# Will this change to a Trainium2 kernel pass its check?

The kernel runs 3 model parts in a row (sana, mpt1b, qwenmoe) on the 8 cores of one Trainium2 chip. It is written with Tile and Bass and kept as a source tree under src/, which a build step joins into one file. The check builds it, runs it in the instruction-level simulator with the race detector on, and compares the outputs with a reference. The source before the change passes.

## The change

~~~diff
--- a/src/mpt1b/order.py
+++ b/src/mpt1b/order.py
@@ -19,6 +19,8 @@
             ln_in.turn(k, i + 1)
         qkv.values(k, i)
         qkv.turn(k, i)
+        if i == 0:
+            ln_mid.put_means(k)
         if i:
             attend.mix(k, i - 1)
     ln_mid.scale_weight(k, 2)
--- a/src/sana/order.py
+++ b/src/sana/order.py
@@ -71,7 +71,7 @@
     mix.attend(k, 3)
     mix.turn(k, 3)
     ln_mid.put_means(k)
-    alibi.make(k)
+    next_mid.share_means(k)
 def mlp(k):
     acts.use(k, acts.GELU)
     pe.warm(k, 26, 4)
@@ -100,12 +100,11 @@
     pe.warm(k, 8, 4)
     up.step(k, 3)
     up.turn(k, 3)
-    next_mid.share_means(k)
+    alibi.make(k)
     acts.use(k, acts.LOG_EXP)
     pe.warm(k, 24, 4)
     down.step(k, 0)
     pe.warm(k, 10, 4)
     for t in range(1, 4):
         down.step(k, t)
-    next_mid.put_means(k)
 
--- a/src/sana/plan.py
+++ b/src/sana/plan.py
@@ -35,7 +35,7 @@
     "midws": ("work", 34432, (P, 19), F32),
     "midwm": ("work", 34528, (P, 19), F32),
     "midwb": ("work", 34624, (P, 19), F32),
-    "bcol": ("work", 35488, (P, CHUNKS), BF),
+    "bcol": ("work", 30208, (P, CHUNKS), BF),
     "kt": ("work", 0, (P, TILES, HEAD_COLS), BF),
     "vt": ("work", 2304, (P, TILES, HEAD_COLS), BF),
     "qs": ("work", 4608, (P, 2, HEAD_COLS), BF),
~~~

## Review

The diff moves put_means, share_means and alibi.make between phases and moves bcol to work offset 30208. Where are these names, and the midw tiles beside them in the plan hunk, defined and used across src/?

~~~text
$ grep -rnE 'put_means|share_means|alibi\.|bcol|midw|next_mid' src
src/mpt1b/ln_mid.py:8:def share_means(k):
src/mpt1b/ln_mid.py:10:    ln_cols.share_means(k, NORM, "m.wo")
src/mpt1b/ln_mid.py:11:def put_means(k):
src/mpt1b/ln_mid.py:12:    ln_cols.put_means(k, NORM, "m.wo")
src/mpt1b/plan.py:28:    "mmidws": ("work", 34976, (P, CHUNKS), F32),
src/mpt1b/plan.py:29:    "mmidwm": ("work", 35040, (P, CHUNKS), F32),
src/mpt1b/plan.py:30:    "mmidwb": ("work", 35104, (P, CHUNKS), F32),
src/mpt1b/plan.py:31:    "mmidwg": ("work", 35168, (P, 8, CHUNKS), F32),
src/sana/ln_mid.py:10:def share_means(k):
src/sana/ln_mid.py:14:    ln_cols.share_means(k, NORM, "sana.wo", "bo")
src/sana/ln_mid.py:15:def put_means(k):
src/sana/ln_mid.py:17:    ln_cols.put_means(k, NORM, "sana.wo")
src/sana/ln_mid.py:18:    bias = b["midwm"][:, 18:19]
src/sana/order.py:3:from src.mpt1b import ln_mid as next_mid
src/sana/order.py:47:            ln_mid.share_means(k)
src/sana/order.py:51:            alibi.load(k, t - 2)
src/sana/order.py:73:    ln_mid.put_means(k)
src/sana/order.py:74:    alibi.make(k)
src/sana/order.py:103:    next_mid.share_means(k)
src/sana/order.py:110:    next_mid.put_means(k)
src/sana/plan.py:34:    "midwg": ("work", 33824, (P, 8, 19), F32),
src/sana/plan.py:35:    "midws": ("work", 34432, (P, 19), F32),
src/sana/plan.py:36:    "midwm": ("work", 34528, (P, 19), F32),
src/sana/plan.py:37:    "midwb": ("work", 34624, (P, 19), F32),
src/sana/plan.py:38:    "bcol": ("work", 35488, (P, CHUNKS), BF),
src/sana/up.py:16:    nc.vector.tensor_copy(b["bcol"][:], b["cols"][:, B_M : B_M + CHUNKS]).then_inc(k.sem("bcol"), 1)
src/sana/up.py:17:    nc.tensor.wait_ge(k.sem("bcol"), 1)
src/sana/up.py:22:    pairs = [(b["bcol"][:, c : c + 1].to_broadcast([P, P]), w[:, c, :]) for c in range(CHUNKS)]
src/schedule.py:31:        alibi.table(k)
src/common/ln_cols.py:18:def share_means(k, s, weight, rows=None):
src/common/ln_cols.py:26:def put_means(k, s, weight):
~~~

The grep showed bcol written and read in src/sana/up.py lines 16 to 22 and the mmidw tiles at work 34976 to 35168 in src/mpt1b/plan.py. What are the tiles in src/sana/plan.py around offset 30208, and how long are they?

~~~text
$ cat -n src/sana/plan.py | sed -n '1,75p'
1	import concourse.bass as bass
2	from src.common.kit import BF, F32, P
3	from src.common.stream import wide
4	from src.sana.config import BROW, CHUNKS, COLS, DIM, HEAD_COLS, ONES, REPEATED, TILES
5	CORE = ("core_a", "core_b", "hbm")
6	SHARDS = {
7	    "sana_w_o": (None, CORE), "sana_b_o": (CORE,),
8	    "sana_w_mup": (None, CORE), "sana_b_mup": (CORE,), "sana_w_mdown": (None, CORE), "sana_b_mdown": (CORE,),
9	}
10	BUFFERS = {
11	    "x": ("c", 0, (P, TILES, DIM), BF),
12	    "h": ("a", 0, (P, TILES, CHUNKS, P), BF),
13	    "mixT": ("b", 0, (P, TILES, CHUNKS, P), BF),
14	    "h2T": ("a", 0, (P, TILES, CHUNKS, P), BF),
15	    "hidT": ("b", 0, (P, TILES, CHUNKS, P), BF),
16	    **{f"y0_{t}": ("c", 4480 * t, (P, 8, COLS), BF) for t in range(TILES)},
17	    "brow": ("keep", 1408, (1, BROW), BF),
18	    "bo": ("keep", 2560, (P, COLS), BF),
19	    "xres": ("keep", 4832, (P, TILES, COLS), BF),
20	    "x1": ("keep", 7072, (P, TILES, COLS), F32),
21	    "lnst": ("keep", 11552, (P, TILES, 5, 6), F32),
22	    "lnmv": ("keep", 12032, (P, TILES, 2), F32),
23	    "lntmp": ("keep", 12064, (P, TILES), F32),
24	    "lnr": ("keep", 12096, (P, TILES), F32),
25	    "midst": ("keep", 12128, (P, TILES, 1, 6), F32),
26	    "midgot": ("keep", 12224, (P, TILES, 8, 6), F32),
27	    "midmv": ("keep", 12992, (P, TILES, 2), F32),
28	    "midtmp": ("keep", 13024, (P, TILES), F32),
29	    "midr": ("keep", 13056, (P, TILES), F32),
30	    "midmean": ("keep", 1024, (P, TILES), F32),
31	    "mid0": ("keep", 1056, (P, TILES), F32),
32	    "bvec": ("work", 30464, (P, COLS), F32),
33	    "ut": ("work", 31584, (P, 2, COLS), F32),
34	    "midwg": ("work", 33824, (P, 8, 19), F32),
35	    "midws": ("work", 34432, (P, 19), F32),
36	    "midwm": ("work", 34528, (P, 19), F32),
37	    "midwb": ("work", 34624, (P, 19), F32),
38	    "bcol": ("work", 35488, (P, CHUNKS), BF),
39	    "kt": ("work", 0, (P, TILES, HEAD_COLS), BF),
40	    "vt": ("work", 2304, (P, TILES, HEAD_COLS), BF),
41	    "qs": ("work", 4608, (P, 2, HEAD_COLS), BF),
42	    "qT": ("work", 5760, (P, 3, TILES * P), BF),
43	    "saug": ("work", 8832, (P, 3, 132), BF),
44	    "den": ("work", 9632, (P, 2, 3, 4), F32),
45	    "rec": ("work", 9728, (P, 2, 3, 4), F32),
46	    "ms": ("work", 9824, (P, 2, HEAD_COLS), BF),
47	    "mixO": ("work", 10976, (P, TILES, 256), BF),
48	    "mixR": ("work", 13024, (32, TILES, P), BF),
49	    "zs": ("work", 14048, (P, 2, HEAD_COLS), BF),
50	    "h2O": ("work", 15200, (P, TILES, 256), BF),
51	    "h2R": ("work", 17248, (32, TILES, P), BF),
52	    "hs": ("work", 18272, (P, 2, HEAD_COLS), BF),
53	    "hidO": ("work", 19424, (P, TILES, 256), BF),
54	    "hidR": ("work", 21472, (32, TILES, P), BF),
55	    "ys": ("work", 22496, (P, TILES, COLS), BF),
56	}
57	def first_column(engine, core):
58	    first = core * HEAD_COLS - ((core + 1) >> 3) * REPEATED
59	    return engine.snap(first.with_bounds(min_val=0, max_val=DIM - HEAD_COLS))
60	def _heads(k, source, bias):
61	    def parts(slot):
62	        cols = bass.ds(k.head0, HEAD_COLS)
63	        rows = source[0:2176, cols].rearrange("(k p) c -> p k c", p=P)
64	        last = [(slot[0:ONES, 17, :], source[2176:DIM, cols]), (slot[ONES : ONES + 1, 17, :], bias[cols].unsqueeze(0))]
65	        return [(slot[:, 0:17, :], rows), *last]
66	    return parts
67	def clear_chunks(k):
68	    v, b = k.nc.vector, k.buf
69	    for name in ("sana.wk", "sana.wv", "sana.wq"):
70	        v.memset(b[name][ONES:P, 17, :], 0.0)
71	    v.memset(b["sana.wo"][0:REPEATED, 14, :], 0.0)
72	    for name in ("sana.wup", "sana.wdown"):
73	        v.memset(b[name][96:P, 17, :], 0.0)
74	    v.memset(b["h"][ONES:P, :, 17, :], 0.0).then_inc(k.sem("chunks"), 1)
75	    v.wait_ge(k.sem("chunks"), 1)
~~~

The same grep pointed to src/common/ln_cols.py lines 18 and 26 for share_means and put_means. Which engines, queues, semaphores and tiles do they use?

~~~text
$ cat -n src/common/ln_cols.py | sed -n '1,75p'
1	from dataclasses import dataclass
2	from src.common.consts import EPS
3	from src.common.exchange import arrival, gather_rows
4	from src.common.kit import ALU, AX
5	from src.common.norm import inverse_root_on_pool, stats
6	from src.common.outbox import turn_out
7	@dataclass(frozen=True)
8	class ColumnNorm:
9	    tag: str
10	    tiles: int
11	    sums: int
12	    means: int
13	    gains: int
14	    cols: int
15	    width: int
16	    flips: tuple
17	    blocks: tuple
18	def share_means(k, s, weight, rows=None):
19	    nc, b, sem = k.nc, k.buf, k.sem("mid_w")
20	    sums, chunks = b[s.tag + "ws"], b[weight].shape[1]
21	    nc.vector.tensor_reduce(sums[:, 0:chunks], b[weight][:, :, 0 : s.cols], AX.X, ALU.add).then_inc(sem, 1)
22	    if rows is not None:
23	        nc.vector.tensor_reduce(sums[:, chunks : chunks + 1], b[rows][:], AX.X, ALU.add).then_inc(sem, 1)
24	    nc.gpsimd.wait_ge(sem, s.sums + (1 if rows is None else 2))
25	    gather_rows(k, b[s.tag + "wg"][:], sums[:], arrival(k, s.tag + "w", 0))
26	def put_means(k, s, weight):
27	    nc, b, sem = k.nc, k.buf, k.sem("mid_m")
28	    mean, back, w = b[s.tag + "wm"], b[s.tag + "wb"], b[weight]
29	    chunks = w.shape[1]
30	    high, low = w[:, :, s.cols], w[:, :, s.cols + 1]
31	    nc.vector.wait_ge(arrival(k, s.tag + "w", 0), 16)
32	    nc.vector.tensor_reduce(back[:], b[s.tag + "wg"][:].rearrange("p r c -> p c r"), AX.X, ALU.add).then_inc(sem, 1)
33	    nc.vector.wait_ge(sem, s.means + 1)
34	    nc.vector.tensor_scalar(mean[:], back[:], 1.0 / s.width, None, ALU.mult).then_inc(sem, 1)
35	    nc.vector.wait_ge(sem, s.means + 2)
36	    nc.vector.tensor_copy(high, mean[:, 0:chunks]).then_inc(sem, 1)
37	    nc.vector.wait_ge(sem, s.means + 3)
38	    nc.vector.tensor_copy(back[:, 0:chunks], high).then_inc(sem, 1)
39	    nc.vector.wait_ge(sem, s.means + 4)
40	    nc.vector.tensor_tensor(low, mean[:, 0:chunks], back[:, 0:chunks], op=ALU.subtract).then_inc(sem, 1)
41	def center(k, s, i, n, acc, before, first, x1, z):
42	    nc, b = k.nc, k.buf
43	    mean = b[s.tag + "mean"][:, i : i + 1]
44	    nc.vector.wait_ge(k.full[n % 4], n // 4 + 1)
45	    nc.vector.tensor_reduce(mean, acc[:, s.cols : s.cols + 2], AX.X, ALU.add).then_inc(k.sem("mid_c"), 1)
46	    nc.vector.tensor_tensor(x1, acc[:, 0 : s.cols], before, op=ALU.add).then_inc(k.free[n % 4], 1)
47	    if i >= 2:
48	        m = s.flips[i - 2]
49	        nc.vector.wait_ge(k.full[4 + m % 3], m // 3 + 1)
50	    nc.vector.wait_ge(k.sem("mid_c"), s.tiles + i + 1)
51	    nc.vector.wait_ge(k.free[n % 4], n // 4 + 1)
52	    nc.vector.tensor_scalar(z[:, i % 2, 0 : s.cols], x1, mean, first, ALU.subtract, ALU.subtract).then_inc(k.sem("mid_z"), 1)
53	def share(k, s, i, x1):
54	    nc, b, sem = k.nc, k.buf, k.sem("mid_s")
55	    stats(nc, b[s.tag + "st"][:, i], x1, s.cols).then_inc(sem, 1)
56	    nc.gpsimd.wait_ge(sem, s.tiles + i + 1)
57	    gather_rows(k, b[s.tag + "got"][:, i], b[s.tag + "st"][:, i, 0, :], arrival(k, s.tag, i))
58	def turn(k, s, i, z, main, rest=None):
59	    nc, m = k.nc, s.flips[i]
60	    nc.tensor.wait_ge(k.sem("mid_z"), s.tiles + i + 1)
61	    bank = turn_out(k, m, z[:, i % 2, :], s.blocks)
62	    nc.scalar.wait_ge(k.full[4 + m % 3], m // 3 + 1)
63	    last = nc.scalar.copy(main, bank[:, 0:256])
64	    if rest is not None:
65	        last = nc.scalar.copy(rest, bank[0 : s.blocks[2], 256:384])
66	    last.then_inc(k.free[4 + m % 3], 1)
67	    nc.gpsimd.wait_ge(k.free[4 + m % 3], m // 3 + 1)
68	def root(k, s, i):
69	    nc, b, v = k.nc, k.buf, k.sem("mid_v")
70	    mv, square = b[s.tag + "mv"], b[s.tag + "tmp"][:, i : i + 1]
71	    nc.vector.wait_ge(arrival(k, s.tag, i), 16)
72	    nc.vector.bn_aggr(mv[:, i, :], b[s.tag + "got"][:, i].rearrange("p r s -> p (r s)")).then_inc(v, 1)
73	    nc.vector.wait_ge(v, 2 * (s.tiles + i) + 1)
74	    nc.vector.tensor_scalar(square, mv[:, i, 1:2], EPS[0], None, ALU.add).then_inc(v, 1)
75	    nc.gpsimd.wait_ge(v, 2 * (s.tiles + i) + 2)
~~~

The grep put the moved calls at src/sana/order.py lines 74 to 110. In what order do the phases of this file issue the calls around them?

~~~text
$ cat -n src/sana/order.py | sed -n '28,107p'
28	    stream.issue(k, loads[3:])
29	def attention(k):
30	    acts.use(k, acts.LOG_EXP)
31	    state.clear(k)
32	    ln_mid.clear(k)
33	    up.clear(k)
34	    ln_in.measure(k, 0)
35	    consts.cast_tables(k)
36	    ln_in.normalize(k, 0)
37	    consts.turn_vectors(k, 0)
38	    ln_in.turn(k, 0)
39	    ln_in.measure(k, 1)
40	    pe.warm(k, 20, 1)
41	    for t in range(4):
42	        project.keys(k, t)
43	        if t < 3:
44	            ln_in.normalize(k, t + 1)
45	            ln_in.turn(k, t + 1)
46	        if t == 2:
47	            ln_mid.share_means(k)
48	        if t < 2:
49	            ln_in.measure(k, t + 2)
50	        else:
51	            alibi.load(k, t - 2)
52	        project.values(k, t)
53	    consts.turn_vectors(k, 1)
54	    up.prepare(k)
55	    k.nc.gpsimd.wait_ge(k.sem("door"), 16)
56	    project.query(k, 0)
57	    state.gather(k)
58	    project.query(k, 1)
59	    project.turn_query(k, 0)
60	    mix.attend(k, 0)
61	    project.query(k, 2)
62	    mix.turn(k, 0)
63	    project.turn_query(k, 1)
64	    mix.attend(k, 1)
65	    project.query(k, 3)
66	    mix.turn(k, 1)
67	    project.turn_query(k, 2)
68	    mix.attend(k, 2)
69	    project.turn_query(k, 3)
70	    mix.turn(k, 2)
71	    mix.attend(k, 3)
72	    mix.turn(k, 3)
73	    ln_mid.put_means(k)
74	    alibi.make(k)
75	def mlp(k):
76	    acts.use(k, acts.GELU)
77	    pe.warm(k, 26, 4)
78	    out.step(k, 0)
79	    out.step(k, 1)
80	    ln_mid.turn(k, 0)
81	    out.share(k, 0)
82	    out.step(k, 2)
83	    ln_mid.turn(k, 1)
84	    out.share(k, 1)
85	    out.step(k, 3)
86	    ln_mid.turn(k, 2)
87	    out.share(k, 2)
88	    ln_mid.turn(k, 3)
89	    out.share(k, 3)
90	    ln_mid.root(k, 0)
91	    up.step(k, 0)
92	    ln_mid.root(k, 1)
93	    up.step(k, 1)
94	    up.turn(k, 0)
95	    ln_mid.root(k, 2)
96	    up.turn(k, 1)
97	    up.step(k, 2)
98	    ln_mid.root(k, 3)
99	    up.turn(k, 2)
100	    pe.warm(k, 8, 4)
101	    up.step(k, 3)
102	    up.turn(k, 3)
103	    next_mid.share_means(k)
104	    acts.use(k, acts.LOG_EXP)
105	    pe.warm(k, 24, 4)
106	    down.step(k, 0)
107	    pe.warm(k, 10, 4)
~~~

The plan of sana places bvec at 30464 and no other sana work tile at 30208; share_means increments mid_w on the vector engine, and put_means waits for the arrival there. Which tiles does src/ place in the work region?

~~~text
$ grep -rnE '"work"|WORK|"keep", *[0-9]+|"wt|"ali|CHUNKS =|COLS =' src
src/mpt1b/config.py:3:CHUNKS = 16
src/mpt1b/config.py:4:COLS = 256
src/mpt1b/alibi.py:16:    nc.vector.tensor_scalar(b["m.neg"][:], b["m.slope"][:], -1.0, None, ALU.mult).then_inc(k.sem("alibi"), 1)
src/mpt1b/alibi.py:17:    nc.vector.wait_ge(k.sem("alibi"), 1)
src/mpt1b/alibi.py:20:        nc.vector.scalar_tensor_tensor(b["m.alibi"][:, h, :], gap, b["m.neg"][:, h : h + 1], mask, ALU.mult, ALU.add).then_inc(k.sem("alibi"), 1)
src/mpt1b/plan.py:14:    "m.res": ("keep", 4832, (P, TILES, COLS), BF),
src/mpt1b/plan.py:15:    "m.x1": ("keep", 7072, (P, TILES, COLS), F32),
src/mpt1b/plan.py:16:    "m.alibi": ("keep", 13120, (P, 2, 384), F32),
src/mpt1b/plan.py:17:    "m.slope": ("keep", 16192, (P, 2), BF),
src/mpt1b/plan.py:18:    "m.neg": ("keep", 17472, (P, 2), F32),
src/mpt1b/plan.py:19:    "mmidst": ("keep", 16224, (P, TILES, 1, 6), F32),
src/mpt1b/plan.py:20:    "mmidgot": ("keep", 16320, (P, TILES, 8, 6), F32),
src/mpt1b/plan.py:21:    "mlnst": ("keep", 16896, (P, TILES, 4, 6), F32),
src/mpt1b/plan.py:22:    "mlnmv": ("keep", 17184, (P, TILES, 2), F32),
src/mpt1b/plan.py:23:    "mlntmp": ("keep", 17216, (P, TILES), F32),
src/mpt1b/plan.py:24:    "mlnr": ("keep", 17248, (P, TILES), F32),
src/mpt1b/plan.py:25:    "mmidmv": ("keep", 17280, (P, TILES, 2), F32),
src/mpt1b/plan.py:26:    "mmidtmp": ("keep", 17312, (P, TILES), F32),
src/mpt1b/plan.py:27:    "mmidr": ("keep", 17344, (P, TILES), F32),
src/mpt1b/plan.py:28:    "mmidws": ("work", 34976, (P, CHUNKS), F32),
src/mpt1b/plan.py:29:    "mmidwm": ("work", 35040, (P, CHUNKS), F32),
src/mpt1b/plan.py:30:    "mmidwb": ("work", 35104, (P, CHUNKS), F32),
src/mpt1b/plan.py:31:    "mmidwg": ("work", 35168, (P, 8, CHUNKS), F32),
src/mpt1b/plan.py:32:    "mmidmean": ("work", 35680, (P, TILES), F32),
src/mpt1b/plan.py:33:    "m.max": ("keep", 17376, (P, 6), F32),
src/mpt1b/plan.py:34:    "m.sum": ("keep", 17408, (P, 6), F32),
src/mpt1b/plan.py:35:    "m.inv": ("keep", 17440, (P, 6), F32),
src/mpt1b/plan.py:36:    "m.qkT": ("work", 0, (P, 4, TILES * P), BF),
src/mpt1b/plan.py:37:    "m.v": ("work", 3072, (P, TILES, COLS), BF),
src/mpt1b/plan.py:38:    "m.s": ("work", 4608, (P, 2, 384), F32),
src/mpt1b/plan.py:39:    "m.p": ("work", 7680, (P, 2, 384), BF),
src/mpt1b/plan.py:40:    "m.pT": ("work", 9216, (P, 2, 384), BF),
src/mpt1b/plan.py:41:    "m.mixO": ("work", 10976, (P, TILES, COLS), BF),
src/mpt1b/plan.py:42:    "m.zs": ("work", 14048, (P, 2, COLS), BF),
src/mpt1b/plan.py:43:    "m.h2O": ("work", 15200, (P, TILES, COLS), BF),
src/mpt1b/plan.py:44:    "m.z": ("work", 24736, (P, 2, DIM), BF),
src/mpt1b/plan.py:45:    "m.gap": ("work", 24736, (P, 2, 384), F32),
src/mpt1b/plan.py:46:    "m.qk": ("work", 32928, (P, 2, 512), BF),
src/mpt1b/plan.py:53:    "m.ys": ("work", 12512, (P, TILES, COLS), BF),
src/mpt1b/plan.py:54:    "m.hid": ("work", 32928, (P, 2, 512), BF),
(123 lines in all)
~~~

The first grep showed next_mid.share_means at src/mpt1b/ln_mid.py line 8 passing the weight m.wo. Which sums and means offsets does its NORM carry, and what guards m.wo before the reduce?

~~~text
$ cat -n src/mpt1b/ln_mid.py | sed -n '1,40p'
1	from src.common import ln_cols
2	from src.common.exchange import arrival, gather_rows
3	from src.common.stream import filled
4	from src.mpt1b.config import COLS, DIM, F_MID, G_M
5	from src.sana.config import CHUNKS as CHUNKS0
6	from src.sana.config import TILES as TILES0
7	NORM = ln_cols.ColumnNorm("mmid", TILES0, 2, 5, CHUNKS0, COLS, DIM, F_MID, (128, 128))
8	def share_means(k):
9	    k.nc.vector.wait_ge(filled(k, "m.wo"), 16)
10	    ln_cols.share_means(k, NORM, "m.wo")
11	def put_means(k):
12	    ln_cols.put_means(k, NORM, "m.wo")
13	def share(k, i):
14	    ln_cols.share(k, NORM, i, k.buf["m.x1"][:, i, :])
15	def root(k, i):
16	    ln_cols.root(k, NORM, i)
17	def turn(k, i):
18	    b = k.buf
19	    ln_cols.turn(k, NORM, i, b["m.zs"], b["m.h2O"][:, i, :])
20	    gather_rows(k, b["m.h2T"][:, i].rearrange("p (r g) f -> p r (g f)", g=2), b["m.h2O"][:, i, :], arrival(k, "mh2", i))
21	def scale_weight(k, j):
22	    k.nc.vector.wait_ge(filled(k, f"m.up{j}"), 16)
23	    ln_cols.scale_weight(k, k.nc.vector, [k.buf[f"m.up{j}"][:, c, :] for c in range(4)], G_M + 4 * j)
~~~

The first grep placed bcol's write and reads in src/sana/up.py lines 16 to 22. What orders them, and when does the last read run?

~~~text
$ cat -n src/sana/up.py | sed -n '1,60p'
1	from src.common import ln_cols
2	from src.common.arena import SIDE
3	from src.common.exchange import arrival
4	from src.common.kit import ACT, ALU, P
5	from src.common.outbox import post, turn_out
6	from src.common.pe import chain
7	from src.common.stream import filled
8	from src.sana.config import B_M, B_UP, BIAS, BLOCKS, BROW_PARTS, CHUNKS, COLS, F_UP, G_M, UP
9	from src.sana.dense import product
10	from src.sana.plan import COL_PARTS, COL_RESTS
11	def clear(k):
12	    k.nc.vector.memset(k.buf["hidR"][:], 0.0)
13	def prepare(k):
14	    nc, b, w = k.nc, k.buf, k.buf["sana.wup"]
15	    nc.vector.wait_ge(k.free[SIDE], BIAS)
16	    nc.vector.tensor_copy(b["bcol"][:], b["cols"][:, B_M : B_M + CHUNKS]).then_inc(k.sem("bcol"), 1)
17	    nc.tensor.wait_ge(k.sem("bcol"), 1)
18	    nc.tensor.wait_ge(filled(k, "sana.wup"), 16 * COL_PARTS)
19	    nc.tensor.wait_ge(k.sem("rest.sana.wup"), 16 * COL_RESTS)
20	    nc.tensor.wait_ge(k.sem("brow"), 16 * BROW_PARTS)
21	    nc.tensor.wait_ge(k.free[SIDE], BIAS)
22	    pairs = [(b["bcol"][:, c : c + 1].to_broadcast([P, P]), w[:, c, :]) for c in range(CHUNKS)]
23	    pairs.append((b["ones"][0:1, :], b["brow"][0:1, B_UP : B_UP + COLS]))
24	    chain(nc, k.bank[SIDE][:, 0:COLS], pairs).then_inc(k.full[SIDE], 1)
25	    nc.scalar.wait_ge(k.full[SIDE], BIAS + 1)
26	    nc.scalar.copy(b["bvec"][:], k.bank[SIDE][:, 0:COLS]).then_inc(k.free[SIDE], 1)
27	    nc.gpsimd.wait_ge(k.full[SIDE], BIAS + 1)
28	    ln_cols.scale_weight(k, nc.gpsimd, [w[:, c, :] for c in range(CHUNKS)], G_M)
29	def step(k, t):
30	    nc, b, n = k.nc, k.buf, UP + t
31	    if t == 0:
32	        nc.tensor.wait_ge(k.sem("mid_g"), CHUNKS)
33	    nc.tensor.wait_ge(arrival(k, "h2", t), 32)
34	    acc = product(k, n, t, "h2T", "sana.wup", COL_PARTS)
35	    ut = b["ut"][:, t % 2, :]
36	    nc.vector.wait_ge(k.sem("mid_p"), t + 1)
37	    if t >= 2:
38	        nc.vector.wait_ge(k.sem("up_h"), t - 1)
39	    nc.vector.wait_ge(k.full[n % 4], n // 4 + 1)
40	    nc.vector.scalar_tensor_tensor(ut, acc, b["midr"][:, t : t + 1], b["bvec"][:], ALU.mult, ALU.add).then_inc(k.free[n % 4], 1)
41	    if t >= 2:
42	        m = F_UP[t - 2]
43	        nc.scalar.wait_ge(k.full[4 + m % 3], m // 3 + 1)
44	    nc.scalar.wait_ge(k.free[n % 4], n // 4 + 1)
45	    nc.scalar.activation(b["hs"][:, t % 2, 0:COLS], ut, ACT.Gelu_apprx_tanh).then_inc(k.sem("up_h"), 1)
46	def turn(k, t):
47	    nc, b = k.nc, k.buf
48	    m = F_UP[t]
49	    nc.tensor.wait_ge(k.sem("up_h"), t + 1)
50	    bank = turn_out(k, m, b["hs"][:, t % 2, :], BLOCKS)
51	    nc.vector.wait_ge(k.full[4 + m % 3], m // 3 + 1)
52	    nc.vector.tensor_copy(b["hidO"][:, t, :], bank[:, 0:256])
53	    nc.vector.tensor_copy(b["hidR"][0:24, t, :], bank[0:24, 256:384]).then_inc(k.free[4 + m % 3], 1)
54	    nc.gpsimd.wait_ge(k.free[4 + m % 3], m // 3 + 1)
55	    post(k, b["hidT"], b["hidO"], b["hidR"], "hid", t)
~~~

The cut list gave m.z from work 24736 and mmidws to mmidmean at 34976 to 35680, with the old bcol at 35488 between the start of mmidwg and mmidmean; next_mid waits for filled m.wo. Which further tiles does src/ place in work?

~~~text
$ grep -rnE '"work",? [0-9]{5}|"work"[^,]|m\.wo|sana\.(wo|wup|wdown)"(:|,)|wide\(|"cols"|^CHUNKS =|^DIM =' src
src/mpt1b/ln_mid.py:9:    k.nc.vector.wait_ge(filled(k, "m.wo"), 16)
src/mpt1b/ln_mid.py:10:    ln_cols.share_means(k, NORM, "m.wo")
src/mpt1b/ln_mid.py:12:    ln_cols.put_means(k, NORM, "m.wo")
src/mpt1b/config.py:2:DIM = 2048
src/mpt1b/config.py:3:CHUNKS = 16
src/mpt1b/plan.py:28:    "mmidws": ("work", 34976, (P, CHUNKS), F32),
src/mpt1b/plan.py:29:    "mmidwm": ("work", 35040, (P, CHUNKS), F32),
src/mpt1b/plan.py:30:    "mmidwb": ("work", 35104, (P, CHUNKS), F32),
src/mpt1b/plan.py:31:    "mmidwg": ("work", 35168, (P, 8, CHUNKS), F32),
src/mpt1b/plan.py:32:    "mmidmean": ("work", 35680, (P, TILES), F32),
src/mpt1b/plan.py:41:    "m.mixO": ("work", 10976, (P, TILES, COLS), BF),
src/mpt1b/plan.py:42:    "m.zs": ("work", 14048, (P, 2, COLS), BF),
src/mpt1b/plan.py:43:    "m.h2O": ("work", 15200, (P, TILES, COLS), BF),
src/mpt1b/plan.py:44:    "m.z": ("work", 24736, (P, 2, DIM), BF),
src/mpt1b/plan.py:45:    "m.gap": ("work", 24736, (P, 2, 384), F32),
src/mpt1b/plan.py:46:    "m.qk": ("work", 32928, (P, 2, 512), BF),
src/mpt1b/plan.py:53:    "m.ys": ("work", 12512, (P, TILES, COLS), BF),
src/mpt1b/plan.py:54:    "m.hid": ("work", 32928, (P, 2, 512), BF),
src/mpt1b/plan.py:55:    "m.hidT": ("work", 16736, (P, TILES, 8, P), BF),
src/mpt1b/plan.py:71:    places = (narrow(6), narrow(7), ("work", 24736), narrow(0))
src/mpt1b/out.py:14:    chain(nc, acc, [(b["m.mixT"][:, i, c, :], b["m.wo"][:, c, :]) for c in range(CHUNKS)]).then_inc(k.full[n % 4], 1)
src/qwenmoe/config.py:2:DIM = 2048
src/qwenmoe/config.py:3:CHUNKS = 16
src/qwenmoe/rows.py:50:    gain = b["cols"][:, G_A : G_A + CHUNKS].unsqueeze(2).to_broadcast([P, CHUNKS, TOKENS])
src/qwenmoe/plan.py:23:    "q.s": ("work", 10240, (TOKENS, 4, 2, 64), F32),
src/qwenmoe/plan.py:26:    "q.qm": ("work", 22880, (P, 2, TOKENS, TOKENS), BF),
src/sana/down.py:10:    acc = product(k, n, t, "hidT", "sana.wdown", COL_PARTS, B_DOWN)
src/sana/ln_mid.py:14:    ln_cols.share_means(k, NORM, "sana.wo", "bo")
src/sana/config.py:2:DIM = 2240
src/sana/config.py:3:CHUNKS = 18
src/sana/plan.py:32:    "bvec": ("work", 30464, (P, COLS), F32),
src/sana/plan.py:33:    "ut": ("work", 31584, (P, 2, COLS), F32),
src/sana/plan.py:34:    "midwg": ("work", 33824, (P, 8, 19), F32),
src/sana/plan.py:35:    "midws": ("work", 34432, (P, 19), F32),
src/sana/plan.py:36:    "midwm": ("work", 34528, (P, 19), F32),
src/sana/plan.py:37:    "midwb": ("work", 34624, (P, 19), F32),
src/sana/plan.py:38:    "bcol": ("work", 35488, (P, CHUNKS), BF),
src/sana/plan.py:47:    "mixO": ("work", 10976, (P, TILES, 256), BF),
src/sana/plan.py:48:    "mixR": ("work", 13024, (32, TILES, P), BF),
src/sana/plan.py:49:    "zs": ("work", 14048, (P, 2, HEAD_COLS), BF),
(66 lines in all)
~~~

The list, itself cut at 40 of 66 lines, showed a places tuple in src/mpt1b/plan.py line 71 that uses work 24736, and m.wo without its slot. Where are m.wo and the weights loaded, and which of them can reach 30208?

~~~text
$ cat -n src/mpt1b/plan.py | sed -n '34,100p'
34	    "m.sum": ("keep", 17408, (P, 6), F32),
35	    "m.inv": ("keep", 17440, (P, 6), F32),
36	    "m.qkT": ("work", 0, (P, 4, TILES * P), BF),
37	    "m.v": ("work", 3072, (P, TILES, COLS), BF),
38	    "m.s": ("work", 4608, (P, 2, 384), F32),
39	    "m.p": ("work", 7680, (P, 2, 384), BF),
40	    "m.pT": ("work", 9216, (P, 2, 384), BF),
41	    "m.mixO": ("work", 10976, (P, TILES, COLS), BF),
42	    "m.zs": ("work", 14048, (P, 2, COLS), BF),
43	    "m.h2O": ("work", 15200, (P, TILES, COLS), BF),
44	    "m.z": ("work", 24736, (P, 2, DIM), BF),
45	    "m.gap": ("work", 24736, (P, 2, 384), F32),
46	    "m.qk": ("work", 32928, (P, 2, 512), BF),
47	}
48	MLP_BUFFERS = {
49	    "m.part": ("b", 0, (P, TILES, DIM), BF),
50	    "m.got": ("ring", NARROW, (P, 2, 8, COLS), BF),
51	    "m.y1_0": ("a", 0, (P, 8, COLS), BF),
52	    "m.y1_1": ("a", 4096, (P, 8, COLS), BF),
53	    "m.ys": ("work", 12512, (P, TILES, COLS), BF),
54	    "m.hid": ("work", 32928, (P, 2, 512), BF),
55	    "m.hidT": ("work", 16736, (P, TILES, 8, P), BF),
56	    "m.y1_2": ("a", 8192, (P, 8, COLS), BF),
57	}
58	def _chunks(source):
59	    return lambda slot: [(slot[:, :, 0 : source.shape[1]], source.rearrange("(c p) n -> p c n", p=P))]
60	def _pieces(source, n):
61	    width = DIM // n
62	    rows = source.rearrange("(c p) n -> p c n", p=P)
63	    return lambda slot: [(slot[:, :, width * j : width * (j + 1)], rows[:, :, width * j : width * (j + 1)]) for j in range(n)]
64	def loads(k):
65	    i, square, more, w = k.ins, (CHUNKS, COLS), (CHUNKS, COLS + 2), k.ins["mpt1b_w_up"]
66	    places = {"v": (10, None), "q": (0, sana.KV + 6), "k": (1, sana.KV + 7), "o": (11, None)}
67	    first = [(f"m.w{n}", narrow(j), more if n == "o" else square, _chunks(i[f"mpt1b_w_{n}"][:, :]), after) for n, (j, after) in places.items()]
68	    free = (sana.QUERY + 3, sana.OUT + 3, sana.OUT + 3, sana.UP + 3)
69	    up = [(f"m.up{j}", narrow(2 + j), (4, MID), _chunks(w[512 * j : 512 * (j + 1), :]), free[j]) for j in range(4)]
70	    w = i["mpt1b_w_down"]
71	    places = (narrow(6), narrow(7), ("work", 24736), narrow(0))
72	    free = (sana.DOWN + 3, sana.DOWN + 3, V[1], QK[2])
73	    down = [(f"m.down{j}", places[j], (2, DIM), _pieces(w[COLS * j : COLS * (j + 1), :], DOWN_PARTS[j]), free[j]) for j in range(4)]
74	    return first, up, down
~~~

The src/mpt1b/ln_mid.py lines showed that share_means waits for filled m.wo on the vector engine, which in the changed order stands before the whole mlp phase. What must be free before a load?

~~~text
$ grep -rnE 'def (issue|filled|freed|narrow|wide|arrival|gather_rows|load|loads|gate|make)|issue\(|Load\(|after=|emptied|used\(|\.guard|order\.(attention|mlp|load|begin)|\.(attention|mlp)\(|stream\.|m\.wo|frees|"xres"|"gap|arena\.' src
src/mpt1b/ln_mid.py:9:    k.nc.vector.wait_ge(filled(k, "m.wo"), 16)
src/mpt1b/ln_mid.py:10:    ln_cols.share_means(k, NORM, "m.wo")
src/mpt1b/ln_mid.py:12:    ln_cols.put_means(k, NORM, "m.wo")
src/mpt1b/alibi.py:6:    k.table["gap"] = k.nc.inline_tensor(both, name="gap")
src/mpt1b/alibi.py:7:def load(k, part):
src/mpt1b/alibi.py:9:        k.nc.scalar.dma_start(out=k.buf["m.gap"][:], in_=k.table["gap"][:, :, :]).then_inc(k.sem("gap"), 16)
src/mpt1b/alibi.py:12:        k.nc.scalar.dma_start(out=k.buf["m.slope"][:], in_=slope).then_inc(k.sem("gap"), 16)
src/mpt1b/alibi.py:13:def make(k):
src/mpt1b/alibi.py:15:    nc.vector.wait_ge(k.sem("gap"), 32)
src/mpt1b/plan.py:64:def loads(k):
src/mpt1b/out.py:14:    chain(nc, acc, [(b["m.mixT"][:, i, c, :], b["m.wo"][:, c, :]) for c in range(CHUNKS)]).then_inc(k.full[n % 4], 1)
src/qwenmoe/project.py:7:def load(k):
src/qwenmoe/plan.py:57:def loads(k):
src/sana/order.py:5:def load(k, loads):
src/sana/order.py:15:    stream.issue(k, loads[0:1])
src/sana/order.py:17:    stream.issue(k, loads[1:2])
src/sana/order.py:19:    k.nc.gpsimd.wait_ge(stream.filled(k, "sana.wv"), 16 * plan.HEAD_PARTS)
src/sana/order.py:25:    stream.issue(k, loads[2:3])
src/sana/order.py:28:    stream.issue(k, loads[3:])
src/sana/plan.py:19:    "xres": ("keep", 4832, (P, TILES, COLS), BF),
src/sana/plan.py:96:def load_rests(k):
src/sana/plan.py:101:def loads(k):
src/sana/ln_in.py:8:def load(k, t, queue):
src/sana/dense.py:19:def load_rows(k):
src/sana/out.py:9:def load(k):
src/sana/out.py:12:        k.nc.sync.dma_start(out=k.buf["xres"][:, t, :], in_=source[:, ROWS[t], :]).then_inc(k.sem("xres"), 16)
src/sana/out.py:16:    nc.gpsimd.wait_ge(k.sem("xres"), 16 * TILES)
src/sana/out.py:18:        nc.gpsimd.tensor_tensor(b["x1"][:, t, :], b["xres"][:, t, :], b["bo"][:], op=ALU.add).then_inc(k.sem("out_p"), 1)
src/schedule.py:37:        stream.place_loads(k, [*first, *m_first, *q_keys, *m_ups, *m_downs, *q_first, *q_last])
src/schedule.py:40:            sana.attention(k)
src/schedule.py:41:            sana.mlp(k)
src/schedule.py:44:            stream.issue(k, [*m_ups, *m_downs])
src/schedule.py:45:            mpt1b.attention(k)
src/schedule.py:48:            stream.issue(k, q_keys)
src/schedule.py:50:            stream.issue(k, q_first)
src/schedule.py:96:    stream.issue(k, loads)
src/common/stream.py:5:def wide(j):
src/common/stream.py:7:def narrow(j):
src/common/stream.py:12:def filled(k, name):
src/common/stream.py:14:def issue(k, loads):
(45 lines in all)
~~~

The plan gives m.wo narrow slot 11 and no free to wait for, so the reset of sana slots is not its guard. m.z, from work 24736, lies over m.gap, which alibi.make now reads later. Who writes m.z, who waits on alibi and mid_m, and where is m_first issued?

~~~text
$ grep -rnE 'm_first|"mid_m"|"m\.z"|"m\.alibi"|sem\("alibi"|"m\.gap"|"cols": |^(NARROW|WIDE|SLOT)|return .ring.|first, up, down|sem\("mid_w"' src
src/mpt1b/alibi.py:9:        k.nc.scalar.dma_start(out=k.buf["m.gap"][:], in_=k.table["gap"][:, :, :]).then_inc(k.sem("gap"), 16)
src/mpt1b/alibi.py:16:    nc.vector.tensor_scalar(b["m.neg"][:], b["m.slope"][:], -1.0, None, ALU.mult).then_inc(k.sem("alibi"), 1)
src/mpt1b/alibi.py:17:    nc.vector.wait_ge(k.sem("alibi"), 1)
src/mpt1b/alibi.py:19:        gap, mask = b["m.gap"][:, 0, :], b["m.gap"][:, 1, :]
src/mpt1b/alibi.py:20:        nc.vector.scalar_tensor_tensor(b["m.alibi"][:, h, :], gap, b["m.neg"][:, h : h + 1], mask, ALU.mult, ALU.add).then_inc(k.sem("alibi"), 1)
src/mpt1b/plan.py:16:    "m.alibi": ("keep", 13120, (P, 2, 384), F32),
src/mpt1b/plan.py:44:    "m.z": ("work", 24736, (P, 2, DIM), BF),
src/mpt1b/plan.py:45:    "m.gap": ("work", 24736, (P, 2, 384), F32),
src/mpt1b/plan.py:74:    return first, up, down
src/mpt1b/ln_in.py:22:    ln_rows.normalize(k, NORM, i, _rows(k, i), k.buf["m.z"][:, i % 2, :])
src/mpt1b/ln_in.py:24:    ln_rows.turn(k, NORM, i, k.buf["m.z"][:, i % 2, :], k.buf["m.h"][:, i])
src/mpt1b/attend.py:16:        nc.vector.wait_ge(k.sem("alibi"), 3)
src/mpt1b/attend.py:19:        s, p, bias = b["m.s"][:, h, 0:width], b["m.p"][:, h, 0:width], b["m.alibi"][:, h, 384 - width : 384]
src/mpt1b/out.py:10:        nc.tensor.wait_ge(k.sem("mid_m"), ln_mid.NORM.means + 5)
src/sana/out.py:23:        nc.tensor.wait_ge(k.sem("mid_m"), 5)
src/schedule.py:35:        m_first, m_ups, m_downs = m_plan.loads(k)
src/schedule.py:37:        stream.place_loads(k, [*first, *m_first, *q_keys, *m_ups, *m_downs, *q_first, *q_last])
src/schedule.py:39:            sana.load(k, [*first, *m_first])
src/common/stream.py:3:WIDE, NARROW = 10_368, 8_192
src/common/consts.py:13:    "cols": ("keep", 512, (P, 120), F32),
src/common/ln_cols.py:19:    nc, b, sem = k.nc, k.buf, k.sem("mid_w")
src/common/ln_cols.py:27:    nc, b, sem = k.nc, k.buf, k.sem("mid_m")
~~~

m.z is filled in src/mpt1b/ln_in.py line 22 through ln_rows, and attend.py line 16 waits for alibi 3; mid_m waits are 5 in sana out and means + 5 in mpt1b out; m_first enters sana.load. Those lines did not name the engine writing m.z. Which work tiles, also in src/common, begin above 23000, and can one hold 30208 to 30244?

~~~text
$ grep -rnE '"work", *(2[3-9]|3[0-9])[0-9]{3}|"work", *[^0-9 ]|"work"[^,]|(vector|gpsimd|scalar)\.[a-z_]+\((z|out=z)[^a-z]' src
src/mpt1b/plan.py:28:    "mmidws": ("work", 34976, (P, CHUNKS), F32),
src/mpt1b/plan.py:29:    "mmidwm": ("work", 35040, (P, CHUNKS), F32),
src/mpt1b/plan.py:30:    "mmidwb": ("work", 35104, (P, CHUNKS), F32),
src/mpt1b/plan.py:31:    "mmidwg": ("work", 35168, (P, 8, CHUNKS), F32),
src/mpt1b/plan.py:32:    "mmidmean": ("work", 35680, (P, TILES), F32),
src/mpt1b/plan.py:44:    "m.z": ("work", 24736, (P, 2, DIM), BF),
src/mpt1b/plan.py:45:    "m.gap": ("work", 24736, (P, 2, 384), F32),
src/mpt1b/plan.py:46:    "m.qk": ("work", 32928, (P, 2, 512), BF),
src/mpt1b/plan.py:54:    "m.hid": ("work", 32928, (P, 2, 512), BF),
src/mpt1b/plan.py:71:    places = (narrow(6), narrow(7), ("work", 24736), narrow(0))
src/sana/plan.py:32:    "bvec": ("work", 30464, (P, COLS), F32),
src/sana/plan.py:33:    "ut": ("work", 31584, (P, 2, COLS), F32),
src/sana/plan.py:34:    "midwg": ("work", 33824, (P, 8, 19), F32),
src/sana/plan.py:35:    "midws": ("work", 34432, (P, 19), F32),
src/sana/plan.py:36:    "midwm": ("work", 34528, (P, 19), F32),
src/sana/plan.py:37:    "midwb": ("work", 34624, (P, 19), F32),
src/sana/plan.py:38:    "bcol": ("work", 35488, (P, CHUNKS), BF),
src/common/arena.py:4:REGIONS = {"ring": 103_680, "a": 18_432, "b": 18_432, "c": 17_920, "keep": 18_432, "work": 35_904}
src/common/consts.py:15:    "vecs0": ("work", 30208, (ROWS[0], P), BF),
src/common/consts.py:16:    "vecs1": ("work", 29952, (ROWS[1], P), BF),
src/common/consts.py:20:    "tables": ("work", 27808, (P, 532), F32),
src/common/ln_cols.py:52:    nc.vector.tensor_scalar(z[:, i % 2, 0 : s.cols], x1, mean, first, ALU.subtract, ALU.subtract).then_inc(k.sem("mid_z"), 1)
~~~

The list showed vecs0 at work 30208, 256 bytes of columns, so bcol lies over it and ends 220 bytes before bvec; tables and vecs1 lie below. Left open: the vecs0 read side, the engine of m.z and the queue ahead of m.wo. Does the changed kernel pass with those weighed?

## Verdict

1. The change sends the m.wo column sums after attention instead of after up, moves alibi.make behind up.turn and put_means into mpt1b attention, and moves bcol. 2. Old bcol (35488 to 35524) lies in mmidwg (35168 to 35680); with the early gather a faster peer could write there while up.prepare uses it. The move removes that. 3. New bcol (30208 to 30244) lies over vecs0 (30208 to 30464), below bvec at 30464. up.py line 15 makes the vector engine wait for free[SIDE] at BIAS before the write; order.py lines 37 and 53 put both turn_vectors before up.prepare. The body of turn_vectors was not read, so that this count covers the vecs0 read is likely, not closed. This risk weighs most. 4. mid_w: the mpt wait is 2 + 1, after the sana increments. mid_m: sana waits for 5, mpt for 5 + 5; both puts keep their order on the vector engine and the put stands before mpt out. 5. m.gap (24736 to 27808) is read before down and m.z covers it afterwards in mpt1b; the engine of that write is open, but likely follows vector statistics. attend.py line 16 still waits for alibi 3. 6. m.wo has no free to wait for (plan.py line 66) and is issued in sana.load; its wait stands behind attention. The sana loads ahead of it in the queue were not read, so a block is open but unlikely. Nothing found fires; the kernel likely passes.

Forecast: passes.

## The check

~~~text
tile_stack_sana_mpt1b_qwenmoe.py: 44 modules, 1784 lines
Relative error of output 0 in the simulator: 2.815e-03
Relative error of output 1 in the simulator: 4.233e-03
Relative error of output 2 in the simulator: 5.200e-03
1 passed
~~~

## What the pass rests on

The run passed, so vecs0, m.z and the load of m.wo caused no failure. The choice on which safety may rest is the bcol offset, because 35488 lies in mmidwg. Grep pointed to src/common/arena.py line 4 for regions: how does the arena place overlapping tiles and check them?

~~~text
$ cat -n src/common/arena.py | sed -n '1,50p'
1	from concourse import mybir
2	from src.common.kit import F32, P
3	BASE = 16_512
4	REGIONS = {"ring": 103_680, "a": 18_432, "b": 18_432, "c": 17_920, "keep": 18_432, "work": 35_904}
5	ACC, FLIP, SIDE = (0, 1, 2, 3), (4, 5, 6), 7
6	def start_of(region):
7	    names = list(REGIONS)
8	    return BASE + sum(REGIONS[n] for n in names[: names.index(region)])
9	def open_arena(stack, k):
10	    nc = k.nc
11	    assert nc.sbuf_base <= BASE, nc.sbuf_base
12	    slab = nc.sbuf_tensor("arena", [P, BASE + sum(REGIONS.values()) - nc.sbuf_base], mybir.dt.uint8)
13	    stack.enter_context(slab)
14	    for b in range(8):
15	        k.buf[f"bank{b}"] = stack.enter_context(nc.psum_tensor(f"bank{b}", [P, 512], F32))
16	    k.full = [k.sem(f"full{b}") for b in range(8)]
17	    k.free = [k.sem(f"free{b}") for b in range(8)]
18	def place(k, buffers):
19	    for name, (region, offset, shape, dtype) in buffers.items():
20	        size = dtype_size(dtype)
21	        for n in shape[1:]:
22	            size *= n
23	        assert offset % 32 == 0 and offset + size <= REGIONS[region], (name, offset, size)
24	        k.buf[name] = k.nc.alloc_sbuf_tensor_at(name, list(shape), dtype, offset=start_of(region) + offset)
25	def dtype_size(dtype):
26	    return 4 if dtype == F32 else 2
~~~

The order file puts state.gather after up.prepare, and the early mmidwg gather follows mix.attend. Which waits does mix of sana carry?

~~~text
$ grep -rnE 'gather_rows|arrival|wait_ge|^def ' src/sana
src/sana/down.py:1:from src.common.exchange import arrival, gather_rows
src/sana/down.py:6:def step(k, t):
src/sana/down.py:9:    nc.tensor.wait_ge(arrival(k, "hid", t), 32)
src/sana/down.py:11:    nc.vector.wait_ge(k.full[n % 4], n // 4 + 1)
src/sana/down.py:13:    nc.gpsimd.wait_ge(k.free[n % 4], n // 4 + 1)
src/sana/down.py:14:    gather_rows(k, b[f"y0_{t}"][:], b["ys"][:, t, :], arrival(k, "y0", t))
src/sana/mix.py:5:def attend(k, t):
src/sana/mix.py:9:        nc.tensor.wait_ge(k.free[SIDE], STATE + 1)
src/sana/mix.py:10:    nc.tensor.wait_ge(k.free[4 + m % 3], m // 3 + 1)
src/sana/mix.py:11:    nc.tensor.wait_ge(k.free[n % 4], n // 4)
src/sana/mix.py:18:    nc.vector.wait_ge(k.full[n % 4], n // 4 + 1)
src/sana/mix.py:20:    nc.vector.wait_ge(v, 2 * t + 1)
src/sana/mix.py:22:    nc.vector.wait_ge(v, 2 * t + 2)
src/sana/mix.py:25:        nc.vector.wait_ge(k.full[4 + m % 3], m // 3 + 1)
src/sana/mix.py:29:def turn(k, t):
src/sana/mix.py:32:    nc.tensor.wait_ge(k.free[n % 4], n // 4 + 1)
src/sana/mix.py:34:    nc.scalar.wait_ge(k.full[4 + m % 3], m // 3 + 1)
src/sana/mix.py:37:    nc.gpsimd.wait_ge(k.free[4 + m % 3], m // 3 + 1)
src/sana/ln_mid.py:8:def clear(k):
src/sana/ln_mid.py:10:def share_means(k):
src/sana/ln_mid.py:11:    k.nc.vector.wait_ge(filled(k, "sana.wo"), 16 * OUT_PARTS)
src/sana/ln_mid.py:12:    k.nc.vector.wait_ge(k.sem("rest.sana.wo"), 16 * OUT_RESTS)
src/sana/ln_mid.py:13:    k.nc.vector.wait_ge(k.sem("bo"), 16)
src/sana/ln_mid.py:15:def put_means(k):
src/sana/ln_mid.py:20:def turn(k, t):
src/sana/ln_mid.py:24:def root(k, t):
src/sana/order.py:5:def load(k, loads):
src/sana/order.py:14:    k.nc.sync.wait_ge(k.sem("chunks"), 2)
src/sana/order.py:18:    k.nc.gpsimd.wait_ge(k.sem("chunks"), 2)
src/sana/order.py:19:    k.nc.gpsimd.wait_ge(stream.filled(k, "sana.wv"), 16 * plan.HEAD_PARTS)
src/sana/order.py:29:def attention(k):
src/sana/order.py:55:    k.nc.gpsimd.wait_ge(k.sem("door"), 16)
src/sana/order.py:75:def mlp(k):
src/sana/project.py:9:def _pairs(k, t, weight):
src/sana/project.py:12:def keys(k, t):
src/sana/project.py:16:        nc.tensor.wait_ge(k.sem("chunks"), 2)
src/sana/project.py:18:    nc.scalar.wait_ge(k.full[n % 4], n // 4 + 1)
src/sana/project.py:20:def values(k, t):
src/sana/project.py:23:    nc.scalar.wait_ge(k.full[n % 4], n // 4 + 1)
src/sana/project.py:25:def _product(k, n, t, weight):
(108 lines in all)
~~~

src/sana/order.py lines 37 and 53 call consts.turn_vectors, and the grep placed vecs0 at line 15 of src/common/consts.py. What orders the read of vecs0 before the write of bcol, and which count of free[SIDE] covers it?

~~~text
$ cat -n src/common/consts.py | sed -n '1,80p'
1	import numpy as np
2	from src.common.arena import SIDE
3	from src.common.kit import BF, F32, P
4	from src.common.pe import flip
5	VECTORS = (
6	    (("sana_g_a", 0, 2240), ("sana_b_a", 18, 2240)),
7	    (("sana_g_m", 36, 0), ("sana_b_m", 54, 0), ("mpt1b_g_a", 72, 2048), ("mpt1b_g_m", 88, 2048), ("qwenmoe_g_a", 104, 2048)),
8	)
9	FIRST, ROWS, PARTS = (0, 36), (36, 84), (4, 11)
10	BUFFERS = {
11	    "ident": ("keep", 0, (P, P), BF),
12	    "ones": ("keep", 256, (P, P), BF),
13	    "cols": ("keep", 512, (P, 120), F32),
14	    "eps": ("keep", 992, (P, 4), F32),
15	    "vecs0": ("work", 30208, (ROWS[0], P), BF),
16	    "vecs1": ("work", 29952, (ROWS[1], P), BF),
17	    "smask": ("keep", 1120, (P, 132), BF),
18	    "delta": ("keep", 17504, (P, 16, 16), BF),
19	    "pick": ("keep", 18016, (P, 16), BF),
20	    "tables": ("work", 27808, (P, 532), F32),
21	}
22	EPS = (1e-5, 1e-6, -0.5)
23	def tables(k):
24	    heads, one = np.arange(P) // 32, np.eye(16)
25	    same = np.concatenate([heads[:, None] == heads[None, :], heads[:, None] == np.arange(4)[None, :]], axis=1)
26	    columns = [np.eye(P), same, np.tile(one.reshape(1, -1), (P, 1)), np.tile(one, (8, 1))]
27	    k.table["tables"] = k.nc.inline_tensor(np.concatenate(columns, axis=1).astype(np.float32), name="tables")
28	def fill(k):
29	    nc, b = k.nc, k.buf
30	    for part in range(2):
31	        last = nc.vector.memset(b[f"vecs{part}"][:], 0.0)
32	    last.then_inc(k.sem("const"), 1)
33	    nc.vector.memset(b["ones"][:], 1.0)
34	    for i, e in enumerate(EPS):
35	        last = nc.vector.memset(b["eps"][:, i : i + 1], e)
36	    last.then_inc(k.sem("const"), 1)
37	def load_vectors(k, part, queue):
38	    rows = k.buf[f"vecs{part}"]
39	    queue.wait_ge(k.sem("const"), 1)
40	    for name, column, length in VECTORS[part]:
41	        row, whole, source = column - FIRST[part], length // P, k.ins[name]
42	        parts = [(rows[row : row + whole, :], source[0 : whole * P].rearrange("(k p) -> k p", p=P))]
43	        if not length:
44	            per = source.rearrange("(r f) -> r f", r=8)
45	            parts = [(rows[row + g : row + 16 : 2, :], per[:, P * g : P * (g + 1)]) for g in range(2)]
46	            for h, w in ((0, 16), (1, 8)):
47	                out = rows[row + 16 + h : row + 17 + h, :].rearrange("o (r p) -> o r p", r=8)[:, :, 0:w]
48	                parts.append((out, per[:, 256 + 16 * h : 256 + 16 * h + w].unsqueeze(0)))
49	        if length % P:
50	            parts.append((rows[row + whole : row + whole + 1, 0 : length % P], source[whole * P : length].unsqueeze(0)))
51	        for out, in_ in parts:
52	            queue.dma_start(out=out, in_=in_).then_inc(k.sem(f"vecs{part}"), 16)
53	def load_tables(k):
54	    k.nc.scalar.dma_start(out=k.buf["tables"][:], in_=k.table["tables"][:, :]).then_inc(k.sem("tables"), 16)
55	def cast_tables(k):
56	    nc, b = k.nc, k.buf
57	    nc.vector.wait_ge(k.sem("tables"), 16)
58	    at = 0
59	    for name, width in (("ident", P), ("smask", 132), ("delta", 256), ("pick", 16)):
60	        out = b[name][:].rearrange("p a c -> p (a c)") if name == "delta" else b[name][:]
61	        nc.vector.tensor_copy(out, b["tables"][:, at : at + width]).then_inc(k.sem("cast"), 1)
62	        at += width
63	def turn_vectors(k, part):
64	    nc, b = k.nc, k.buf
65	    nc.tensor.wait_ge(k.sem("cast"), 1)
66	    nc.tensor.wait_ge(k.sem(f"vecs{part}"), 16 * PARTS[part])
67	    bank, n = k.bank[SIDE][:].bitcast(BF), ROWS[part]
68	    if part:
69	        nc.tensor.wait_ge(k.free[SIDE], part)
70	    flip(nc, bank, [b[f"vecs{part}"][:, :]], b["ident"]).then_inc(k.full[SIDE], 1)
71	    nc.vector.wait_ge(k.full[SIDE], part + 1)
72	    out = b["cols"][:, FIRST[part] : FIRST[part] + n]
73	    nc.vector.tensor_copy(out, bank[:, 0:n]).then_inc(k.free[SIDE], 1)
~~~

consts.py lines 69 to 73 close the vecs0 hazard by the counts of free[SIDE]. arena.py line 24 puts tiles at fixed offsets without a check of overlap. The sana list was cut before state.py: is state.gather local to the core, and what does the exchange wait for?

~~~text
$ grep -rnE 'def gather|def gather_rows|def arrival|all_gather|collective|door|remote|dma_start\(|wait_inc|STATE|state\.gather|def mix|acquire' src
src/mpt1b/alibi.py:9:        k.nc.scalar.dma_start(out=k.buf["m.gap"][:], in_=k.table["gap"][:, :, :]).then_inc(k.sem("gap"), 16)
src/mpt1b/alibi.py:12:        k.nc.scalar.dma_start(out=k.buf["m.slope"][:], in_=slope).then_inc(k.sem("gap"), 16)
src/mpt1b/ln_in.py:14:    k.nc.sync.dma_start(out=k.buf["m.res"][:, i, :], in_=rows[:, bass.ds(k.core * COLS, COLS)]).then_inc(k.sem("m.res"), 16)
src/mpt1b/attend.py:37:def mix(k, i):
src/qwenmoe/project.py:11:        nc.scalar.dma_start(out=b["q.bias"][:, COLS * j : COLS * (j + 1)], in_=source).then_inc(k.sem("q.bias"), 16)
src/qwenmoe/project.py:14:        nc.scalar.dma_start(out=b["q." + name][:], in_=source).then_inc(k.sem("q.angles"), 16)
src/qwenmoe/project.py:17:    k.nc.sync.dma_start(out=k.buf["q.res"][:], in_=k.buf["m.ys"][1:ROWS:2, 0, :]).then_inc(k.sem("q.res"), 16)
src/qwenmoe/attend.py:64:def mix(k):
src/sana/mix.py:4:from src.sana.config import F_MIX, F_QUERY, GROUPS, MIX, STATE
src/sana/mix.py:9:        nc.tensor.wait_ge(k.free[SIDE], STATE + 1)
src/sana/config.py:12:BIAS, STATE, SIDE_END = 2, 3, 4
src/sana/order.py:6:    exchange.open_doors(k)
src/sana/order.py:55:    k.nc.gpsimd.wait_ge(k.sem("door"), 16)
src/sana/order.py:57:    state.gather(k)
src/sana/state.py:3:from src.sana.config import GROUPS, KV, STATE, TILES
src/sana/state.py:6:def gather(k):
src/sana/state.py:10:    nc.tensor.wait_ge(k.free[SIDE], STATE)
src/sana/state.py:19:    nc.vector.wait_ge(k.full[SIDE], STATE + 1)
src/sana/plan.py:100:            k.nc.gpsimd.dma_start(out=out, in_=in_).then_inc(k.sem(f"rest.sana.{name}"), 16)
src/sana/ln_in.py:10:    queue.dma_start(out=k.buf["x"][:, t, :], in_=rows).then_inc(k.sem(f"x{t}"), 16)
src/sana/dense.py:22:        k.nc.gpsimd.dma_start(out=row[0:1, at : at + COLS], in_=k.ins[name][:].unsqueeze(0)).then_inc(k.sem("brow"), 16)
src/sana/dense.py:25:    k.nc.gpsimd.dma_start(out=k.buf["bo"][:], in_=source).then_inc(k.sem("bo"), 16)
src/sana/out.py:12:        k.nc.sync.dma_start(out=k.buf["xres"][:, t, :], in_=source[:, ROWS[t], :]).then_inc(k.sem("xres"), 16)
src/schedule.py:25:    k.nc.sync.dma_start(out=k.outs[out][t * P : (t + 1) * P, :], in_=name.rearrange("p r c -> p (r c)"))
src/schedule.py:60:        k.nc.sync.dma_start(out=outs[2][:, :], in_=k.buf["q.y2"][:].rearrange("t r c -> t (r c)"))
src/common/stream.py:20:            sp.dma_start(out=slot_part, in_=source).then_inc(filled(k, name), 16)
src/common/consts.py:52:            queue.dma_start(out=out, in_=in_).then_inc(k.sem(f"vecs{part}"), 16)
src/common/consts.py:54:    k.nc.scalar.dma_start(out=k.buf["tables"][:], in_=k.table["tables"][:, :]).then_inc(k.sem("tables"), 16)
src/common/exchange.py:3:def arrival(k, what, t):
src/common/exchange.py:5:def open_doors(k):
src/common/exchange.py:6:    k.nc.gpsimd.remote_sem_update_broadcast(k.sem("door"), k.sem("sent"), bir_kernel_barrier=GROUP)
src/common/exchange.py:8:    return k.nc.gpsimd.remote_dma_broadcast_einops(dst, src, remote_sem=sem, local_sem=k.sem("sent"), **pattern)
src/common/exchange.py:9:def gather_rows(k, dst, src, sem):
src/common/exchange.py:11:def gather_rest(k, dst, src, sem):
src/common/exchange.py:13:def gather_tokens(k, dst, src, sem):
src/common/exchange.py:18:    k.nc.gpsimd.remote_sem_update_broadcast(k.sem(name), k.sem("sent"))
~~~

ln_cols.py line 3 imports gather_rows and arrival from src/common/exchange.py. How does gather_rows send, and does the sender wait for a peer before writing mmidwg?

~~~text
$ cat -n src/common/exchange.py | sed -n '1,60p'
1	from src.common.kit import CORES
2	GROUP = [list(range(CORES))]
3	def arrival(k, what, t):
4	    return k.sem(f"got.{what}{t}")
5	def open_doors(k):
6	    k.nc.gpsimd.remote_sem_update_broadcast(k.sem("door"), k.sem("sent"), bir_kernel_barrier=GROUP)
7	def _send(k, dst, src, sem, **pattern):
8	    return k.nc.gpsimd.remote_dma_broadcast_einops(dst, src, remote_sem=sem, local_sem=k.sem("sent"), **pattern)
9	def gather_rows(k, dst, src, sem):
10	    _send(k, dst, src, sem, repeat="R p f -> S p R f")
11	def gather_rest(k, dst, src, sem):
12	    _send(k, dst, src, sem, repeat="R (h p) f -> S (R p) h f", sizes=dict(h=2))
13	def gather_tokens(k, dst, src, sem):
14	    _send(k, dst, src, sem, repeat="R p f -> S (R p) f")
15	def scatter_columns(k, dst, src, sem):
16	    _send(k, dst, src, sem, rearrange="R p (S f) -> S p R f")
17	def return_credit(k, name):
18	    k.nc.gpsimd.remote_sem_update_broadcast(k.sem(name), k.sem("sent"))
~~~

Sana's state.py showed only local semaphore counts, and exchange.py lines 9 and 10 send without a wait for the receiving core. A peer's early column sums therefore have no order with this core's bcol accesses. Does the changed order with bcol back at work 35488 get caught?

bcol at 30208 keeps the early column sums of mpt1b off memory in use. At 35488 it lies in mmidwg (35168 to 35680), which peers now write by broadcast right after their attention. The local vector copy and tensor reads in up.prepare come before this core's own send, but no line read makes a peer wait for them: state uses local semaphores and gather_rows waits for none. The race detector should report the remote write against the write or reads of bcol.

~~~diff
--- a/src/sana/plan.py
+++ b/src/sana/plan.py
@@ -35,7 +35,7 @@
     "midws": ("work", 34432, (P, 19), F32),
     "midwm": ("work", 34528, (P, 19), F32),
     "midwb": ("work", 34624, (P, 19), F32),
-    "bcol": ("work", 30208, (P, CHUNKS), BF),
+    "bcol": ("work", 35488, (P, CHUNKS), BF),
     "kt": ("work", 0, (P, TILES, HEAD_COLS), BF),
     "vt": ("work", 2304, (P, TILES, HEAD_COLS), BF),
     "qs": ("work", 4608, (P, 2, HEAD_COLS), BF),
~~~

The build should pass. In the run the race detector should report a data race between a peer's remote write into mmidwg and the access of bcol in src/sana/up.py, line 16 or 22.

~~~text
tile_stack_sana_mpt1b_qwenmoe.py: 44 modules, 1784 lines
E   concourse.bass_interp.WorkerRaceCondition: Worker process crashed during simulation: 1 (exit code 1), 2 (exit code 1), 3 (exit code 1), 4 (exit code 1), 7 (exit code 1), 8 (exit code 1)
E   Worker 1 raised bass_rust.RaceCondition: Multi-core race on timed_kernel/mmidwg_172: prior op issued by core 0, current op issued by core 5 (detected on core 0)
E   WRITE(timed_kernel/mmidwg_172) without proper synchronization with prior op READ(timed_kernel/bcol_134) which is core 0 PE instruction #239, but this WRITE is only synchronized with core 0 PE instructions through #183.
E   Prior Instruction I-826 :  PE Matmult wait:S[free7]>=2 out=[dt.float32@bank7_set:[[512, 128], [1, 280]]] in=[dt.bfloat16@timed_kernel/sana.wup_234_set:[[5040, 128], [1, 280]], dt.bfloat16@timed_kernel/bcol_134_set:[[18, 128], [0, 128]]] start_tensor_calc=True stop_tensor_calc=False tile_size=(128, 128) tile_position=(0, 0)  layer=timed_kernel
E   Current Instruction I-1130 :  PL RemoteDMABroadcastHostgenTriggerAnt wait:S[mid_w]>=3 out=[dt.float32@timed_kernel/mmidwg_172_set:[[128, 128], [1, 128]]] in=[dt.float32@timed_kernel/mmidws_169_set:[[16, 128], [1, 16]]] contiguous_bytes=64 remote_sem=162 remote_sem_name=got.mmidw0 local_sem_update=SyncUpdate(sync_type='semaphore', id=119, ant_name='sent', update_mode='sem-add-imm', update_value=16, update_reg=None) src_stride_d=0 src_stride_i=262144 src_stride_j=0 dst_stride_s=64 dst_stride_i=262144 dst_stride_j=0 dim_i=128 dim_j=1 dst_shared=False cce=0 cce_dtype=0 replica_group_size=8 port_peer_only=False  layer=timed_kernel
E   Prior READ AP: PhysicalAccessPattern(ap=[[18, 128], [0, 128]], offset=0, dtype=dt.bfloat16, dynamic_ap_info=None, memref='timed_kernel/bcol_134', memsetref='timed_kernel/bcol_134_set', shape_register=None, bass_ap=None)
E   Current WRITE AP: PhysicalAccessPattern(ap=[[128, 128], [1, 16]], offset=80, dtype=dt.float32, dynamic_ap_info=None, memref='timed_kernel/mmidwg_172', memsetref='timed_kernel/mmidwg_172_set', shape_register=None, bass_ap=None)
E   Shadow view of prior READ:436
E   Shadow view of current WRITE:853
E   Prior Instruction Traceback:
E     File "test_sim_stack_sana_mpt1b_qwenmoe.py", line 1161, in test_tile_stack_sana_mpt1b_qwenmoe
E       _rtest()
E     File "test_sim_stack_sana_mpt1b_qwenmoe.py", line 867, in test_tile_stack_sana_mpt1b_qwenmoe
E       _ret = tile_stack_sana_mpt1b_qwenmoe_kernel(tc, ins, outs)
E     File "src/main.py:8, in tile_stack_sana_mpt1b_qwenmoe_kernel
E       schedule__run(tc, ins, outs)
E     File "src/schedule.py:40, in schedule__run
E       sana_order__attention(k)
E     File "src/sana/order.py:54, in sana_order__attention
E       sana_up__prepare(k)
E     File "src/sana/up.py:24, in sana_up__prepare
E       common_pe__chain(nc, k.bank[common_arena__SIDE][:, 0:sana_config__COLS], pairs).then_inc(k.full[common_arena__SIDE], 1)
E     File "src/common/pe.py:4, in common_pe__chain
E       last = nc.tensor.matmul(out, lhsT, rhs, start=first and i == 0, stop=close and i == len(pairs) - 1)
E   Current Instruction Traceback:
E     File "test_sim_stack_sana_mpt1b_qwenmoe.py", line 1161, in test_tile_stack_sana_mpt1b_qwenmoe
E       _rtest()
E     File "test_sim_stack_sana_mpt1b_qwenmoe.py", line 867, in test_tile_stack_sana_mpt1b_qwenmoe
E       _ret = tile_stack_sana_mpt1b_qwenmoe_kernel(tc, ins, outs)
E     File "src/main.py:8, in tile_stack_sana_mpt1b_qwenmoe_kernel
E       schedule__run(tc, ins, outs)
E     File "src/schedule.py:40, in schedule__run
E       sana_order__attention(k)
E     File "src/sana/order.py:74, in sana_order__attention
E       mpt1b_ln_mid__share_means(k)
E     File "src/mpt1b/ln_mid.py:10, in mpt1b_ln_mid__share_means
E       common_ln_cols__share_means(k, mpt1b_ln_mid__NORM, "m.wo")
E     File "src/common/ln_cols.py:25, in common_ln_cols__share_means
E       common_exchange__gather_rows(k, b[s.tag + "wg"][:], sums[:], common_exchange__arrival(k, s.tag + "w", 0))
E     File "src/common/exchange.py:10, in common_exchange__gather_rows
...
E       return k.nc.gpsimd.remote_dma_broadcast_einops(dst, src, remote_sem=sem, local_sem=k.sem("sent"), **pattern)
E     File "concourse/bass.py", line 830, in remote_dma_broadcast_einops
E   (The other workers' errors are in this exception's `raised`, and on stderr.)
1 failed
~~~

## Why

The changed kernel passes with bcol at work 30208 in src/sana/plan.py, outside mmidwg (35168 to 35680), which other cores now write at the end of sana attention. With bcol back at 35488 and the new order kept, the run raised RaceCondition: core 5's broadcast into mmidwg, from src/sana/order.py line 74, was not ordered with core 0's matmul read of bcol, from src/sana/up.py line 24. At 30208 bcol lies over vecs0; full[SIDE] and free[SIDE] order the read of vecs0 before the bcol write, but no run isolates this, nor the moves of alibi.make and put_means. In these runs the early broadcast raced where mmidwg overlapped bcol and held where it did not; the source before the change passed with the overlap and the broadcast after up.turn.

Read before the verdict: src/sana/plan.py:1-75, src/common/ln_cols.py:1-75, src/sana/order.py:28-107, src/mpt1b/ln_mid.py:1-40, src/sana/up.py:1-60, src/mpt1b/plan.py:34-100.
